# Will this change to a Trainium2 kernel pass its check?

The kernel runs 3 model parts in a row (jina, sd15, granite350) on the 8 cores of one Trainium2 chip. It is written with Tile and Bass and kept as a source tree under src/, which a build step joins into one file. The check builds it, runs it in the instruction-level simulator with the race detector on, and compares the outputs with a reference. The source before the change passes.

## The change

~~~diff
--- a/src/schedule.py
+++ b/src/schedule.py
@@ -75,9 +75,9 @@
     u = j_attend.units(k.jina.crit, 0) + j_attend.units(k.jina.rest, 3)
     steps = (j_attend.scores, j_attend.weigh, j_attend.invert, j_attend.turn, j_attend.mix)
     return [lambda i, *bank, f=f: f(k, u[i], *bank) for f in steps]
-def _keys(k, keys, n, bank, at=0):
-    for _ in range(n):
-        keys.send((bank, at))
+def _keys(k, n, *banks):
+    for i in range(n):
+        k.keys.send(banks[i % len(banks)])
 def _drip(drip, n):
     for _ in range(n):
         next(drip, None)
@@ -87,7 +87,7 @@
     s, x, r, b, c = _units(k)
     k.keys = g_keys.drip(k)
     next(k.keys)
-    turn = lambda n: lambda: _keys(k, k.keys, n, ps.P1, 512)
+    turn = lambda n: lambda: _keys(k, n, (ps.b4, 0), (ps.b5, 0))
     s(0, ps.P0), s(1, ps.P1), x(0, ps.P0), x(1, ps.P1), s(2, ps.P0), r(0), r(1), b(0), x(2, ps.P0)
     c(0), b(1), r(2), c(1), b(2), c(2)
     exchange.scatter(k, crit.mix_in[:], crit.mix[:])
@@ -100,7 +100,9 @@
     exchange.gather(k, k.sd15.cross[:], k.sd15.pack[:], "side")
     ffn.table(k, ffn.TANH)
     j_mixer.add_bias(k, crit)
-    r(3), b(3), s(4, ps.P0), x(4, ps.P0), c(3), turn(6)(), s(5, ps.P0), x(5, ps.P0)
+    r(3), b(3), s(4, ps.P0), x(4, ps.P0), c(3)
+    _keys(k, 6, (ps.P1, 512), (ps.b6, 0))
+    s(5, ps.P0), x(5, ps.P0)
     s_load.feed(k, crit.all)
     g_load.past_keys(k, 1, None)
     banks = (ps.P1[:, 0:512], 0), (ps.P1[:, 512:1024], 1), (ps.b6[:], 2)
@@ -115,7 +117,7 @@
     t, ps, rest, crit = k.sd15, k.ps, k.jina.rest, k.jina.crit
     every, sums = t.all[:, :, 0:160], t.sums[:, :, 0:160]
     s, x, r, b, c = _units(k)
-    turn = lambda n: lambda: _keys(k, k.keys, n, ps.P1, 512)
+    turn = lambda n: lambda: _keys(k, n, (ps.b4, 0), (ps.b5, 0))
     _norm(k, s_own.first_job(k, crit.y_t), turn(2), turn(1))
     exchange.gather(k, every, t.h[:].rearrange(FLAT))
     r(6), b(6), s(7, ps.P0), x(7, ps.P0), c(6), s(8, ps.P0), x(8, ps.P0), r(7), b(7), c(7)
@@ -138,7 +140,7 @@
     s_cross.add_bias(k, "sd15_b_co")
     s_cross.scores(k)
     ffn.table(k, ffn.TANH)
-    _keys(k, k.keys, 2, ps.P0)
+    _keys(k, 2, (ps.b4, 0), (ps.b5, 0))
     s_cross.values(k)
     ffn.table(k, ffn.LOGS)
     s_cross.project(k)
@@ -167,7 +169,7 @@
     drip(6)
     ffn.table(k, ffn.LOGS)
     norm.rms(k, g_project.job(k, "a"))
-    _keys(k, k.keys, 2, ps.P0)
+    _keys(k, 2, (ps.b4, 0), (ps.b5, 0))
     g_project.project(k)
     drip(6)
     ffn.table(k, ffn.TANH)
~~~

## Review

The diff moves key turns of k.keys from the banks P1 and P0 to b4, b5 and b6; the six after c(3) alternate between P1 and b6. The first hunks lie in src/schedule.py. Which calls run between the turn callbacks, and which banks do those calls name?

~~~text
$ cat -n src/schedule.py | sed -n '60,135p'
60	    j_qkv.turn(k)
61	    j_qkv.keys(k)
62	    consts.spread_own(k, ps.b6)
63	    j_attend.gaps(k)
64	    vectors.make(k, 0, ps.b7)
65	    j_load.own(k)
66	    s_load.memory(k)
67	    s_load.own(k, None)
68	    vectors.load(k, name(sd15.VECTORS + granite.VECTORS), "sp")
69	    g_keys.shift_table(k)
70	    s_load.cross(k, None)
71	    j_qkv.project(k)
72	    j_attend.biases(k)
73	    g_load.past_keys(k, 0, None)
74	def _units(k):
75	    u = j_attend.units(k.jina.crit, 0) + j_attend.units(k.jina.rest, 3)
76	    steps = (j_attend.scores, j_attend.weigh, j_attend.invert, j_attend.turn, j_attend.mix)
77	    return [lambda i, *bank, f=f: f(k, u[i], *bank) for f in steps]
78	def _keys(k, keys, n, bank, at=0):
79	    for _ in range(n):
80	        keys.send((bank, at))
81	def _drip(drip, n):
82	    for _ in range(n):
83	        next(drip, None)
84	def _jina(k):
85	    t, ps = k.jina, k.ps
86	    crit = t.crit
87	    s, x, r, b, c = _units(k)
88	    k.keys = g_keys.drip(k)
89	    next(k.keys)
90	    turn = lambda n: lambda: _keys(k, k.keys, n, ps.P1, 512)
91	    s(0, ps.P0), s(1, ps.P1), x(0, ps.P0), x(1, ps.P1), s(2, ps.P0), r(0), r(1), b(0), x(2, ps.P0)
92	    c(0), b(1), r(2), c(1), b(2), c(2)
93	    exchange.scatter(k, crit.mix_in[:], crit.mix[:])
94	    j_mixer.own_rows(k)
95	    s_memory.make(k)
96	    s(3, ps.P0), x(3, ps.P0)
97	    j_mixer.project(k, crit)
98	    _norm(k, j_mixer.job(k, crit, "a"), lambda: warm(k, ps.P1, 3, 512), lambda: warm(k, ps.P1, 2, 512))
99	    exchange.gather(k, crit.all[:], crit.x1_b[:].rearrange(FLAT))
100	    exchange.gather(k, k.sd15.cross[:], k.sd15.pack[:], "side")
101	    ffn.table(k, ffn.TANH)
102	    j_mixer.add_bias(k, crit)
103	    r(3), b(3), s(4, ps.P0), x(4, ps.P0), c(3), turn(6)(), s(5, ps.P0), x(5, ps.P0)
104	    s_load.feed(k, crit.all)
105	    g_load.past_keys(k, 1, None)
106	    banks = (ps.P1[:, 0:512], 0), (ps.P1[:, 512:1024], 1), (ps.b6[:], 2)
107	    ffn.whole(k, j_mixer.net(k, crit), (ps.P1, ps.b6), banks)
108	    ffn.table(k, ffn.LOGS)
109	    exchange.scatter(k, crit.sums[:], crit.all[:])
110	    r(4), r(5), b(4), s(6, ps.P0), x(6, ps.P0), c(4), b(5), c(5)
111	    vectors.make(k, 1, ps.b6)
112	    j_mixer.total(k, crit)
113	    _norm(k, j_mixer.job(k, crit, "m"), turn(2), turn(1))
114	def _sd15(k):
115	    t, ps, rest, crit = k.sd15, k.ps, k.jina.rest, k.jina.crit
116	    every, sums = t.all[:, :, 0:160], t.sums[:, :, 0:160]
117	    s, x, r, b, c = _units(k)
118	    turn = lambda n: lambda: _keys(k, k.keys, n, ps.P1, 512)
119	    _norm(k, s_own.first_job(k, crit.y_t), turn(2), turn(1))
120	    exchange.gather(k, every, t.h[:].rearrange(FLAT))
121	    r(6), b(6), s(7, ps.P0), x(7, ps.P0), c(6), s(8, ps.P0), x(8, ps.P0), r(7), b(7), c(7)
122	    s_own.residual(k, crit.y_t)
123	    s_own.scores(k)
124	    r(8), b(8), c(8)
125	    g_load.weights(k, "q", t.qk)
126	    s_own.values(k)
127	    exchange.scatter(k, sums, every)
128	    exchange.scatter(k, rest.mix_in[:], rest.mix[:], "side")
129	    rows_out.turn(k, crit.y_t, crit.y, 6, 32, ps.P0)
130	    j_mixer.project(k, rest)
131	    norm.center(k, j_mixer.job(k, rest, "a"))
132	    g_load.weights(k, "kvo", t.sums)
133	    s_cross.total(k)
134	    norm.center(k, s_cross.job(k, "c"))
135	    norm.finish(k, j_mixer.job(k, rest, "a"))
~~~

The look showed _keys called directly at line 103 and driven by _norm callbacks at lines 113 and 119, but not which memory each step writes. The next hunks lie after line 135. Which calls surround the two later _keys calls on P0?

~~~text
$ cat -n src/schedule.py | sed -n '135,205p'
135	    norm.finish(k, j_mixer.job(k, rest, "a"))
136	    norm.finish(k, s_cross.job(k, "c"))
137	    exchange.gather(k, rest.all[:], rest.x1_b[:].rearrange(FLAT), "side")
138	    s_cross.add_bias(k, "sd15_b_co")
139	    s_cross.scores(k)
140	    ffn.table(k, ffn.TANH)
141	    _keys(k, k.keys, 2, ps.P0)
142	    s_cross.values(k)
143	    ffn.table(k, ffn.LOGS)
144	    s_cross.project(k)
145	    g_keys.rotation(k)
146	    k.drip = ffn.drip(k, j_mixer.net(k, rest))
147	    drip = lambda n: lambda: _drip(k.drip, n)
148	    _norm(k, s_cross.job(k, "m"), drip(3), drip(3))
149	    exchange.gather(k, every, t.h[:].rearrange(FLAT))
150	    rows_out.send(k, "j_crit", crit.y, 32, 768, k.outs[0][0:256, :])
151	    ffn.table(k, ffn.TANH)
152	    s_cross.add_bias(k, "sd15_b_down")
153	    j_mixer.add_bias(k, rest)
154	    drip(7)()
155	    g_load.past_values(k, 0, 3, t.all)
156	    ffn.whole(k, s_feed.net(k), (ps.P1, ps.b6, ps.b7), ((ps.b7[:], 0), (ps.P1[:, 0:512], 0), (ps.P1[:, 512:1024], 1)))
157	    exchange.scatter(k, sums, every)
158	    drip(12)()
159	    g_load.past_values(k, 3, 4, t.sums)
160	    g_load.weights(k, ("gate", "up", "down"), None)
161	    s_feed.total(k)
162	def _granite(k):
163	    t, ps, rest, crit = k.granite, k.ps, k.jina.rest, k.jina.crit
164	    every, sums = t.all[:, :, 0:128], t.sums[:, :, 0:128]
165	    drip = lambda n: _drip(k.drip, n)
166	    g_project.start(k, k.sd15.y_t)
167	    drip(6)
168	    ffn.table(k, ffn.LOGS)
169	    norm.rms(k, g_project.job(k, "a"))
170	    _keys(k, k.keys, 2, ps.P0)
171	    g_project.project(k)
172	    drip(6)
173	    ffn.table(k, ffn.TANH)
174	    g_attend.scores(k)
175	    drip(5)
176	    g_attend.weights(k)
177	    drip(3)
178	    g_attend.values(k)
179	    rows_out.turn(k, k.sd15.y_t, k.sd15.y, 5, 32, ps.P0)
180	    ffn.table(k, ffn.LOGS)
181	    drip(3)
182	    g_feed.out_project(k)
183	    norm.rms(k, g_project.job(k, "m"))
184	    exchange.gather(k, every, t.h[:].rearrange(FLAT))
185	    drip(60)
186	    exchange.scatter(k, rest.sums[:], rest.all[:], "side")
187	    rows_out.send(k, "s", k.sd15.y, 32, 640, k.outs[1][:, :])
188	    ffn.table(k, ffn.TANH)
189	    ffn.whole(k, g_feed.net(k), (ps.P1, ps.b6, ps.b7), ((ps.b6[:], 0), (ps.b7[:], 0)))
190	    exchange.scatter(k, sums, every)
191	    ffn.table(k, ffn.LOGS)
192	    warm(k, ps.P1, 5)
193	    g_feed.total(k)
194	    rows_out.turn(k, t.y_t, t.y, 8, 16, ps.P1)
195	    rows_out.send(k, "g", t.y, 16, 1024, k.outs[2][:, :], parity=False, stream=None)
196	    j_mixer.total(k, rest)
197	    norm.layer(k, j_mixer.job(k, rest, "m"))
198	    rows_out.turn(k, rest.y_t, rest.y, 6, 64, ps.P0)
199	    rows_out.send(k, "j_rest", rest.y, 64, 768, k.outs[0][256:768, :])
~~~

The look showed k.drip, made by ffn.drip at line 146, open from line 146 past the _keys call at line 170. Banks b4, b5 and b6 now carry key turns. Which lines of src/ name b4, b5, b6, P0, P1 or the key drip?

~~~text
$ grep -rnE '\bb[4-7]\b|def drip|ps\.P[01]\b.*=|\.keys\b.*(send|next)|"P[01]"|= yield|P0 *=|P1 *=|class .*Psum|space="?PSUM' src
src/schedule.py:58:    warm(k, ps.b7, 10)
src/schedule.py:62:    consts.spread_own(k, ps.b6)
src/schedule.py:64:    vectors.make(k, 0, ps.b7)
src/schedule.py:106:    banks = (ps.P1[:, 0:512], 0), (ps.P1[:, 512:1024], 1), (ps.b6[:], 2)
src/schedule.py:107:    ffn.whole(k, j_mixer.net(k, crit), (ps.P1, ps.b6), banks)
src/schedule.py:111:    vectors.make(k, 1, ps.b6)
src/schedule.py:156:    ffn.whole(k, s_feed.net(k), (ps.P1, ps.b6, ps.b7), ((ps.b7[:], 0), (ps.P1[:, 0:512], 0), (ps.P1[:, 512:1024], 1)))
src/schedule.py:189:    ffn.whole(k, g_feed.net(k), (ps.P1, ps.b6, ps.b7), ((ps.b6[:], 0), (ps.b7[:], 0)))
src/common/ffn.py:51:    banks = (ps.P1[:, 0:512], ps.P1[:, 512:1024], ps.b6[:])
src/common/ffn.py:87:def drip(k, net):
src/common/ffn.py:90:        for weights, bank in ((net.gate, ps.b4), (net.up, ps.b5)):
src/common/ffn.py:99:        bank = (ps.b4, ps.b5)[m % 2]
src/common/ffn.py:108:    with Section(k, "ffn_gate", g, q, u, vectors.tile_of(k, f"{net.name}_b_gate"), k.ps.b4) as s:
src/common/ffn.py:109:        _gate(k, s, net, m, k.ps.b4[:], None)
src/common/ffn.py:111:    with Section(k, "ffn_up", *net.tmp[m % len(net.tmp)], net.hid[m], vectors.tile_of(k, f"{net.name}_b_up"), k.ps.b5) as s:
src/common/ffn.py:112:        _up(k, s, net, m, k.ps.b5[:], None, None, None)
src/jina/mixer.py:8:    return (k.ps.P1, k.ps.b6) if p.part.first == 0 else (k.ps.P0, k.ps.b5)
src/jina/attend.py:52:    t, b, b4, b5, pt, diag = k.jina, u.b, k.ps.b4, k.ps.b5, k.jina.pt[u.d], k.jina.diag[u.d]
src/jina/attend.py:56:            last = mm.turn(k, b4[:, at(j)], t.p[b][:, at(j)], diag[:])
src/jina/attend.py:59:        a = s.act(k.act.copy(out=pt[:, 0:512], in_=b4[:]))
src/jina/attend.py:61:            last = mm.turn(k, b5[:, at(j)], t.p[b][:, at(4 + j)], diag[:])
src/jina/attend.py:65:        d = s.dve(k.dve.tensor_copy(out=pt[:, 512:768], in_=b5[:, 0:256]))
src/jina/attend.py:66:        s.out(s.ACT, a, b4)
src/jina/attend.py:67:        s.out(s.DVE, d, b5)
src/jina/attend.py:70:    bank = k.ps.b5 if u.c == 2 else k.ps.b7
src/jina/qkv.py:15:    used = (t.x_t, t.wq, t.wk, t.wv, t.k_ab, t.k_c, t.q_ab, t.q_c, t.v, k.const.vec[0], ps.P0, ps.P1, ps.b4, ps.b5, ps.b6, ps.b7)
src/jina/qkv.py:39:    s.dve(k.dve.tensor_scalar(out=t.k_ab[:], in0=ps.P0[:, 0:768], scalar1=col("jina_b_k", 0, 128), scalar2=None, op0=ALU.add))
src/jina/qkv.py:40:    n = s.pe(_features(k, ps.b4, t.wq, 0, 128, 384))
src/jina/qkv.py:42:    q = s.dve(k.dve.tensor_scalar(out=t.q_ab[:], in0=ps.b4[:, 0:384], scalar1=col("jina_b_q", 0, 128), scalar2=0.125, op0=ALU.add, op1=ALU.mult))
src/jina/qkv.py:45:    s.act(k.act.activation(out=t.k_c[:], in_=ps.P1[0:64, 0:768], func=ACT.Identity, bias=col("jina_b_k", 1, 64)))
src/jina/qkv.py:46:    n = s.pe(_features(k, ps.b5, t.wq, 128, 192, 384))
src/jina/qkv.py:48:    s.dve(k.dve.tensor_scalar(out=t.q_c[:], in0=ps.b5[0:64, 0:384], scalar1=col("jina_b_q", 1, 64), scalar2=0.125, op0=ALU.add, op1=ALU.mult))
src/jina/qkv.py:49:    for i, bank in enumerate((ps.b6, ps.b7, ps.b4)):
src/jina/qkv.py:50:        if bank is ps.b4:
src/sd15/cross.py:19:        z=t.x[:], z_b=t.z_b[:], src=(t.x, t.z_b), bank=k.ps.b6, t=t, tiles=TILES, n=ROWS, dim=D, gain=f"sd15_g_{x}",
src/sd15/cross.py:52:    with Section(k, "s_cross_values", t.cross, t.cross_mix, t.p, t.pt, *t.diag, ps.P1, ps.b6) as s:
src/sd15/cross.py:54:            last = mm.turn(k, ps.b6[:, 128 * g : 128 * g + 128], t.p[:, g, 0:MEM], t.diag[g][:])
src/sd15/cross.py:57:        a = s.act(k.act.copy(out=t.pt[:, 0], in_=ps.b6[:, 0:256]))
src/sd15/memory.py:5:    t, eye, wide, b4 = k.sd15, k.const.eye, k.ps.P0, k.ps.b4
src/sd15/memory.py:6:    with Section(k, "s_memory", t.mem, t.mem_t, t.wck, t.wcv, t.pack, eye, wide, b4) as s:
(62 lines in all)
~~~

The grep showed that ffn.drip at src/common/ffn.py line 87 uses ps.b4 and ps.b5, the banks that the key turns now take. When the drip yields, does it leave an accumulation in b4 or b5 with a matmul group still open?

~~~text
$ cat -n src/common/ffn.py | sed -n '36,114p'
36	    if tanh:
37	        k.dve.wait_ge(s.ACT, tanh)
38	    k.dve.wait_ge(s.DVE, d)
39	    return s.dve(k.dve.scalar_tensor_tensor(out=net.hid[m][0:w, 0:n], in0=u, scalar=1.0, in1=q, op0=ALU.add, op1=ALU.mult))
40	def _silu(k, s, net, m, gate, up, at):
41	    w, n = net.widths[m], net.n
42	    g, _, u = (v[0:w, 0:n] for v in net.tmp[m % len(net.tmp)])
43	    k.act.wait_ge(s.PE, at)
44	    a = s.act(k.act.activation(out=u, in_=gate[0:w], func=ACT.Tanh, scale=0.5))
45	    k.dve.wait_ge(s.ACT, a)
46	    d = s.dve(k.dve.scalar_tensor_tensor(out=g, in0=u, scalar=1.0, in1=gate[0:w], op0=ALU.add, op1=ALU.mult))
47	    k.dve.wait_ge(s.DVE, d)
48	    return s.dve(k.dve.tensor_tensor(out=net.hid[m][0:w, 0:n], in0=g, in1=up[0:w], op=ALU.mult))
49	def whole(k, net, tensors, acc):
50	    ps, n, units = k.ps, net.n, len(net.widths)
51	    banks = (ps.P1[:, 0:512], ps.P1[:, 512:1024], ps.b6[:])
52	    with Section(k, "ffn", *used(k, net, range(units)), net.down, *tensors) as s:
53	        at = []
54	        for m in range(units):
55	            gate, up = banks[m][:, 0:n], banks[m][:, n : 2 * n]
56	            _acc(k, net, net.gate, m, gate)
57	            p = s.pe(_acc(k, net, net.up, m, up))
58	            at.append(_silu(k, s, net, m, gate, up, p) if net.act == "silu" else _up(k, s, net, m, up, p, *_gate(k, s, net, m, gate, p)))
59	        per, done = 512 // n, [0] * len(acc)
60	        for h in range(units):
61	            k.pe.wait_ge(s.DVE, at[h])
62	            for i, (bank, free) in enumerate(acc):
63	                if free > h:
64	                    continue
65	                tiles = range(per * i, min(per * i + per, net.tiles))
66	                for unit in range(done[i], h + 1):
67	                    last = _sums(k, net, unit, tiles, bank)
68	                done[i] = h + 1
69	                if h == units - 1:
70	                    _leave(k, s, net, tiles, bank, s.pe(last), i % 2 == 0)
71	def _sums(k, net, unit, tiles, bank):
72	    n, w = net.n, net.widths[unit]
73	    for i, m in enumerate(tiles):
74	        last = k.pe.matmul(
75	            bank[:, n * i : n * i + n], lhsT=net.down[0:w, unit, 128 * m : 128 * m + 128], rhs=net.hid[unit][0:w, 0:n],
76	            start=unit == 0 and i == 0, stop=unit == len(net.widths) - 1, skip_group_check=True,
77	        )
78	    return last
79	def _leave(k, s, net, tiles, bank, at, on_act):
80	    src = bank[:, 0 : net.n * len(tiles)].rearrange("p (m r i) -> p m r i", m=len(tiles), r=8)
81	    dst = net.out[:, tiles[0] : tiles[-1] + 1]
82	    if at:
83	        (k.act if on_act else k.dve).wait_ge(s.PE, at)
84	    if on_act:
85	        return s.act(k.act.mul(dst, src, 0.5))
86	    return s.dve(k.dve.tensor_scalar(out=dst, in0=src, scalar1=0.5, scalar2=None, op0=ALU.mult))
87	def drip(k, net):
88	    ps = k.ps
89	    for m in range(len(net.widths)):
90	        for weights, bank in ((net.gate, ps.b4), (net.up, ps.b5)):
91	            lo, w = sum(net.widths[:m]), net.widths[m]
92	            for f in range(net.tiles):
93	                with Section(k, "ffn_drip", net.every, weights, bank) as s:
94	                    s.pe(k.pe.matmul(bank[0:w], lhsT=weights[:, f, lo : lo + w], rhs=net.x(f), start=f == 0, stop=f == net.tiles - 1, skip_group_check=True))
95	                yield
96	        _drip_gate(k, net, m)
97	        _drip_up(k, net, m)
98	    for m in range(net.tiles):
99	        bank = (ps.b4, ps.b5)[m % 2]
100	        for unit in range(len(net.widths)):
101	            with Section(k, "ffn_drip", net.hid[unit], net.down, bank) as s:
102	                s.pe(_sums(k, net, unit, (m,), bank[:]))
103	            yield
104	        with Section(k, "ffn_leave", net.every, bank) as s:
105	            _leave(k, s, net, (m,), bank[:], None, m % 2 == 0)
106	def _drip_gate(k, net, m):
107	    g, q, u = net.tmp[m % len(net.tmp)]
108	    with Section(k, "ffn_gate", g, q, u, vectors.tile_of(k, f"{net.name}_b_gate"), k.ps.b4) as s:
109	        _gate(k, s, net, m, k.ps.b4[:], None)
110	def _drip_up(k, net, m):
111	    with Section(k, "ffn_up", *net.tmp[m % len(net.tmp)], net.hid[m], vectors.tile_of(k, f"{net.name}_b_up"), k.ps.b5) as s:
112	        _up(k, s, net, m, k.ps.b5[:], None, None, None)
113	def total(k, parts, out):
114	    return mm.acc(k, out, ((k.const.eye[:], parts[:, r, :]) for r in range(8)))
~~~

The grep named the banks in src/common/ffn.py and src/schedule.py, but no line of the key drip. Where does g_keys come from, and which lines of src/ yield a value or name the shift table?

~~~text
$ grep -rnE 'yield|g_keys|def shift_table|def rotation|k\.keys|class Section' src
src/schedule.py:7:from src.granite import keys as g_keys
src/schedule.py:69:    g_keys.shift_table(k)
src/schedule.py:88:    k.keys = g_keys.drip(k)
src/schedule.py:89:    next(k.keys)
src/schedule.py:90:    turn = lambda n: lambda: _keys(k, k.keys, n, ps.P1, 512)
src/schedule.py:118:    turn = lambda n: lambda: _keys(k, k.keys, n, ps.P1, 512)
src/schedule.py:141:    _keys(k, k.keys, 2, ps.P0)
src/schedule.py:145:    g_keys.rotation(k)
src/schedule.py:170:    _keys(k, k.keys, 2, ps.P0)
src/common/section.py:1:class Section:
src/common/ffn.py:95:                yield
src/common/ffn.py:103:            yield
src/granite/keys.py:8:    bank, at = yield
src/granite/keys.py:11:        with Section(k, "g_keys", past, keys, eye, bank) as s:
src/granite/keys.py:22:        bank, at = yield
src/granite/keys.py:23:def shift_table(k):
src/granite/keys.py:29:def rotation(k):
~~~

The look at src/common/ffn.py showed that lines 90 to 97 keep the gate sums of a unit in b4 until _drip_gate, after all the up matmuls. The second grep placed the key drip in src/granite/keys.py. What does one key turn write into its bank, how wide, and how is it copied out?

~~~text
$ cat -n src/granite/keys.py | sed -n '1,50p'
1	import numpy as np
2	from concourse import mybir
3	from src.common import mm, vectors
4	from src.common.section import Section
5	ALU = mybir.AluOpType
6	def drip(k):
7	    t, eye = k.granite, k.const.eye
8	    bank, at = yield
9	    for i in range(16):
10	        past, keys, first = t.past[i // 4], t.keys[i // 4], 4 * (i % 4)
11	        with Section(k, "g_keys", past, keys, eye, bank) as s:
12	            for j in range(4):
13	                last = mm.turn(k, bank[:, at + 128 * j : at + 128 * j + 128], past[:, first + j, :], eye[:])
14	            n = s.pe(last)
15	            dst, src = keys[:, first : first + 4, :].rearrange("p i c -> p (i c)"), bank[:, at : at + 512]
16	            if i % 2:
17	                k.act.wait_ge(s.PE, n)
18	                s.act(k.act.copy(out=dst, in_=src))
19	            else:
20	                k.dve.wait_ge(s.PE, n)
21	                s.dve(k.dve.tensor_copy(out=dst, in_=src))
22	        bank, at = yield
23	def shift_table(k):
24	    shift = np.zeros((128, 128), np.float32)
25	    for e in range(128):
26	        shift[e, e + 32 if e % 64 < 32 else e - 32] = 1.0 if e % 64 < 32 else -1.0
27	    table = k.nc.inline_tensor(shift, name="shift_table")
28	    k.stream.load("g_load_shift", [(k.granite.shift, k.granite.shift[:], table[:, :])])
29	def rotation(k):
30	    t, c = k.granite, k.const
31	    cos, sin = (vectors.column(k, f"granite350_{x}") for x in ("cos", "sin"))
32	    with Section(k, "g_rotation", t.rot, t.shift, t.q2, c.eye, c.vec[1]) as s:
33	        d = s.dve(k.dve.tensor_scalar(out=t.shift[:], in0=t.shift[:], scalar1=sin, scalar2=None, op0=ALU.mult))
34	        k.dve.wait_ge(s.DVE, d)
35	        s.dve(k.dve.scalar_tensor_tensor(out=t.rot[:], in0=c.eye[:], scalar=cos, in1=t.shift[:], op0=ALU.mult, op1=ALU.add))
36	        s.dve(k.dve.memset(t.q2[:], 0.0))
~~~

Whether a yield leaves sums in b4 hangs on the number of steps taken and on the net's number of tiles and of units. Which lines of src/ define net, its widths and tiles, _norm, and the turn and transpose helpers in mm?

~~~text
$ grep -rnE 'widths|def (_norm|net|turn|job|transpose|flip)\b|^TILES|^(ROWS|DIM|PARTS|FF|HID|UNITS)|psum|PSUM|b4=' src
src/schedule.py:37:def _norm(k, job, gap, rest):
src/common/mm.py:6:def turn(k, out, src, eye):
src/common/arena.py:43:            setattr(self.ps, f"P{i}", nc.alloc_psum_tensor(f"P{i}", [128, 2 * BANK], F32))
src/common/arena.py:45:            setattr(self.ps, f"b{i}", nc.alloc_psum_tensor(f"b{i}", [128, BANK], F32))
src/common/rows_out.py:4:def turn(k, y_t, y, tiles, rows, bank):
src/common/vectors.py:8:        for name, widths in layer:
src/common/vectors.py:9:            rows[name] = (tile, at, widths)
src/common/vectors.py:10:            at += len(widths)
src/common/vectors.py:16:        tile, at, widths = k.vec_rows[name]
src/common/vectors.py:20:        elif len(set(widths)) == 1:
src/common/vectors.py:21:            loads.append((raw, raw[at : at + len(widths), 0 : widths[0]], src[:].rearrange("(a w) -> a w", w=widths[0])))
src/common/vectors.py:23:            for i, w in enumerate(widths):
src/common/ffn.py:14:    lo, w = sum(net.widths[:m]), net.widths[m]
src/common/ffn.py:17:    w, n = net.widths[m], net.n
src/common/ffn.py:29:    w, n = net.widths[m], net.n
src/common/ffn.py:41:    w, n = net.widths[m], net.n
src/common/ffn.py:50:    ps, n, units = k.ps, net.n, len(net.widths)
src/common/ffn.py:72:    n, w = net.n, net.widths[unit]
src/common/ffn.py:76:            start=unit == 0 and i == 0, stop=unit == len(net.widths) - 1, skip_group_check=True,
src/common/ffn.py:89:    for m in range(len(net.widths)):
src/common/ffn.py:91:            lo, w = sum(net.widths[:m]), net.widths[m]
src/common/ffn.py:100:        for unit in range(len(net.widths)):
src/jina/mixer.py:36:def job(k, p, x):
src/jina/mixer.py:49:def net(k, p):
src/jina/mixer.py:53:        name="jina", act="gelu", tiles=TILES, widths=(128, 128, 128), n=8 * p.part.rows, x=lambda f: x[:, f], every=p.all,
src/jina/attend.py:51:def turn(k, u):
src/jina/qkv.py:5:def turn(k):
src/sd15/cross.py:16:def job(k, x):
src/sd15/feed.py:8:def net(k):
src/sd15/feed.py:12:        name="sd15", act="gelu", tiles=TILES, widths=(128, 128, 64), n=256, x=lambda f: x[:, f], every=t.all,
src/granite/feed.py:19:def net(k):
src/granite/feed.py:23:        name="granite350", act="silu", tiles=TILES, widths=(128, 128), n=128, x=lambda f: x[:, f], every=t.all,
src/granite/project.py:7:def job(k, x):
~~~

The look at src/granite/keys.py showed that each turn fills 512 columns of its bank through mm.turn. The grep gave net "jina" three widths of 128 and put mm.turn at src/common/mm.py line 6. Which flags does mm.turn pass?

~~~text
$ cat -n src/common/mm.py | sed -n '1,40p'
1	def acc(k, out, pairs):
2	    pairs = list(pairs)
3	    for i, (a, b) in enumerate(pairs):
4	        last = k.pe.matmul(out, lhsT=a, rhs=b, start=i == 0, stop=i == len(pairs) - 1)
5	    return last
6	def turn(k, out, src, eye):
7	    return k.pe.matmul(out, lhsT=src, rhs=eye, start=True, stop=True)
~~~

The grep placed _norm at src/schedule.py line 37, with two callbacks, gap and rest. How often does _norm call each, and at which point relative to the norm's own work?

~~~text
$ cat -n src/schedule.py | sed -n '20,59p'
20	from src.sd15 import load as s_load
21	from src.sd15 import memory as s_memory
22	from src.sd15 import own as s_own
23	from src.sd15 import plan as s_plan
24	FLAT = "p m r -> p (m r)"
25	def run(tc, ins, outs):
26	    k = Ctx(tc, ins, outs)
27	    k.const = consts.place(k.arena)
28	    k.jina = j_plan.place(k.arena)
29	    k.sd15 = s_plan.place(k.arena, k.jina)
30	    k.granite = g_plan.place(k.arena, k.jina)
31	    k.vec_rows = vectors.table(jina.VECTORS, sd15.VECTORS + granite.VECTORS)
32	    with tc.manual_schedule():
33	        _begin(k)
34	        _jina(k)
35	        _sd15(k)
36	        _granite(k)
37	def _norm(k, job, gap, rest):
38	    norm.center(k, job)
39	    gap()
40	    norm.finish(k, job)
41	    rest()
42	def _begin(k):
43	    name = lambda layer: [n for n, _ in layer]
44	    t, ps = k.jina, k.ps
45	    j_load.keys(k)
46	    consts.make(k)
47	    k.dve.memset(k.sd15.wcq[:, :, 640:688], 0.0)
48	    k.dve.memset(t.wo_c[64:128], 0.0)
49	    for p in (t.crit, t.rest):
50	        k.dve.memset(p.mix[:], 0.0)
51	    k.pid = k.sp.partition_id()
52	    k.parity = k.sp.snap(k.pid & 1)
53	    j_load.positions(k)
54	    consts.load_own(k)
55	    j_load.others(k)
56	    vectors.load(k, name(jina.VECTORS)[:3], "act")
57	    ffn.table(k, ffn.LOGS)
58	    warm(k, ps.b7, 10)
59	    vectors.load(k, name(jina.VECTORS)[3:], "sp")
~~~

The grep showed class Section at src/common/section.py line 1, which both drips use with their bank. Which orders does a Section set between two users of one bank, and does it know that a bank still holds live sums?

~~~text
$ cat -n src/common/section.py | sed -n '1,70p'
1	class Section:
2	    def __init__(self, k, name, *used):
3	        self.used, self.ended, self.done, self.total = used, [], {}, {}
4	        self.PE, self.ACT, self.DVE, self.POOL = k.sems
5	        self._body = k.tc.tile_critical(name=name, done=self.done)
6	    def __enter__(self):
7	        self._body.__enter__()
8	        return self
9	    def __exit__(self, kind, *rest):
10	        if kind is None:
11	            for sem, n in self.total.items():
12	                self.done.setdefault((sem, n), []).extend(t[:] for t in self.used)
13	        return self._body.__exit__(kind, *rest)
14	    def out(self, sem, count, *tensors):
15	        self.done.setdefault((sem, count), []).extend(t[:] for t in tensors)
16	    def _count(self, sem, inst):
17	        inst.then_inc(sem, 1)
18	        self.total[sem] = self.total.get(sem, 0) + 1
19	        return self.total[sem]
20	    def pe(self, inst):
21	        return self._count(self.PE, inst)
22	    def act(self, inst):
23	        return self._count(self.ACT, inst)
24	    def dve(self, inst):
25	        return self._count(self.DVE, inst)
26	    def pool(self, inst):
27	        return self._count(self.POOL, inst)
~~~

The look showed Section hands its tiles to tile_critical and names no accumulation state; _norm calls gap and rest once each; mm.turn passes start and stop True without skip_group_check. Does the simulator source refuse a start in a bank with open sums?

~~~text
$ grep -rnE 'skip_group_check|pending.?group|accumulation.?group|zero.?region' lib/concourse
(library or docs, not printed)
~~~

The grep gave net "jina" at src/jina/mixer.py line 49 three widths of 128, tiles TILES and n of 8 times the part's rows. How many tiles does TILES mean, and which banks do the norms, projections and totals of both parts use?

~~~text
$ cat -n src/jina/mixer.py | sed -n '1,60p'
1	from types import SimpleNamespace
2	from concourse import mybir
3	from src.common import ffn, mm, vectors
4	from src.common.section import Section
5	from src.jina.config import D, EPS, TILES
6	ACT, ALU = mybir.ActivationFunctionType, mybir.AluOpType
7	def banks(k, p):
8	    return (k.ps.P1, k.ps.b6) if p.part.first == 0 else (k.ps.P0, k.ps.b5)
9	def own_rows(k):
10	    t, bank, eye = k.jina, k.ps.P1, k.const.eye
11	    with Section(k, "j_own", t.xo, t.xo_t, bank, eye, k.const.vec[0]) as s:
12	        for m in range(TILES):
13	            last = mm.turn(k, bank[:, 128 * m : 128 * m + 96], t.xo[:, 128 * m : 128 * m + 128], eye[0:96, 0:96])
14	        n = s.pe(last)
15	        k.dve.wait_ge(s.PE, n)
16	        view = bank[:, 0:768].rearrange("p (m r) -> p m r", m=TILES)[:, :, 0:96]
17	        s.dve(k.dve.tensor_tensor(out=t.xo_t[:], in0=view, in1=vectors.columns(k, "jina_b_o", TILES, 96), op=ALU.add))
18	def _added(k, s, p, n, base):
19	    rows = p.part.rows
20	    view = banks(k, p)[0][:, 0 : TILES * rows].rearrange("p (m r) -> p m r", m=TILES)
21	    k.dve.wait_ge(s.PE, n)
22	    for out in (p.z_b, p.z):
23	        d = s.dve(k.dve.tensor_tensor(out=out[:], in0=view, in1=base, op=ALU.add))
24	        s.out(s.DVE, d, out)
25	def project(k, p):
26	    t, rows, half = k.jina, p.part.rows, p.part.half
27	    wide, _ = banks(k, p)
28	    first = 0 if p.part.first == 0 else 32
29	    with Section(k, "j_project", t.wo_ab, t.wo_c, t.xo_t, p.mix_in, wide) as s:
30	        for m in range(TILES):
31	            cols = slice(128 * m, 128 * m + 128)
32	            ab = ((t.wo_ab[:, g, cols], p.mix_in[:, 2 * g : 2 * g + 2, 0:half]) for g in range(4))
33	            c = ((t.wo_c[:, g, cols], p.mix_in[:, 2 * g : 2 * g + 2, half : 2 * half]) for g in range(4))
34	            last = mm.acc(k, wide[:, rows * m : rows * m + rows], (*ab, *c))
35	        _added(k, s, p, s.pe(last), t.xo_t[:, :, first : first + rows])
36	def job(k, p, x):
37	    outs = [(p.x1_b[:], p.x1_b), (p.x1[:], p.x1)] if x == "a" else [(p.y_t[:], p.y_t)]
38	    return SimpleNamespace(
39	        z=p.z[:], z_b=p.z_b[:], src=(p.z, p.z_b), bank=banks(k, p)[1], t=p, tiles=TILES, n=p.part.rows, dim=D,
40	        gain=f"jina_g_{x}", bias=f"jina_b_{x}", eps=EPS, outs=outs,
41	    )
42	def add_bias(k, p):
43	    with Section(k, "j_bias_down", p.x1, k.const.vec[0]) as s:
44	        s.dve(k.dve.tensor_tensor(out=p.x1[:], in0=p.x1[:], in1=vectors.columns(k, "jina_b_down", TILES, p.part.rows), op=ALU.add))
45	def total(k, p):
46	    wide, _ = banks(k, p)
47	    with Section(k, "j_total", p.sums, p.x1, wide, k.const.eye) as s:
48	        _added(k, s, p, s.pe(ffn.total(k, p.sums, wide[:, 0 : TILES * p.part.rows])), p.x1[:])
49	def net(k, p):
50	    t = k.jina
51	    x = p.all[:].rearrange("p r (m i) -> p m r i", m=TILES)
52	    return SimpleNamespace(
53	        name="jina", act="gelu", tiles=TILES, widths=(128, 128, 128), n=8 * p.part.rows, x=lambda f: x[:, f], every=p.all,
54	        gate=t.w_gate, up=t.w_up, down=t.w_down, tmp=p.big, hid=p.hid, out=x,
55	    )
~~~

The mixer look showed 768 columns in steps of 128, so TILES is 6. The grep in lib/ pointed to a flag in the stub bass_primitives_rust.pyi line 729 and to kernel and numerics lines, but showed no line that decides whether a start over open sums is refused; that stays open. Does the check report wrong values at the keys step of src/schedule.py line 170?

## Verdict

1. The change moves ten key turns of src/granite/keys.py lines 9-22 from P1 and P0 to b4 and b5; the six of line 103 alternate between P1, where three stay, and b6. The number of turns is unchanged: 6+3+3+2+2 = 16.
2. Line 103: the norm of line 98 is finished, so b6 holds no norm sums. Line 113: the bank of the crit norm is b6 (mixer.py line 8). Line 119: the b4 to b7 grep printed 40 of its 62 lines and none of src/sd15/own.py, so the bank of that norm was not seen. Line 141: the rest norm, in b5, ends at line 135. Those turns look sound.
3. Line 170 lies inside k.drip, opened at line 146. Steps taken before it: 3+3 (line 148), 7 (154), 12 (158), 6 (167) = 31. Each unit takes 12 matmuls (two banks, TILES 6), so 31 = 24 + 7.
4. At that point unit 2 has its whole gate sum in b4, unread until _drip_gate (ffn.py line 96), and the first of six up matmuls in b5.
5. The two turns overwrite 512 columns of both banks with start=True (mm.py line 7). Before, P0 kept them apart. A Section lists its tiles in done= but names nothing that would preserve the sums.
6. The first up product in b5 is lost, and the gate reads transposed keys. A third of the hidden units is wrong, which reaches the j_rest output. No race: Sections likely order PE, ACT and DVE through the bank.
7. Open: a group check on mm.turn could refuse this, since it passes no skip flag, while the drip's matmuls do. NaN is unlikely, as the keys are finite.

Forecast: wrong values.

## The check

~~~text
tile_stack_jina_sd15_granite350.py: 35 modules, 1491 lines
Relative error of output 0 in the simulator: 4.049e-01
Relative error of output 1 in the simulator: 7.103e-03
Relative error of output 2 in the simulator: 7.402e-03
E   AssertionError: relative error 4.049176e-01 > 2e-2 in output 0
E   assert 0.40491764884568 < 0.02
1 failed
~~~

## Finding the cause

The check answered with wrong values in output 0 alone, at 4.049e-01, as the verdict held for the jina rows. One possible cure gives the line 170 turns banks that the drip leaves alone. Which banks do the granite project and feed files use around it?

~~~text
$ grep -rnE 'ps\b|bank|wide' src/granite
src/granite/feed.py:12:    t, bank = k.granite, k.ps.P1
src/granite/feed.py:13:    with Section(k, "g_out", t.wo, t.mix, t.x, bank) as s:
src/granite/feed.py:15:            last = mm.acc(k, bank[:, B * m : B * m + B], ((t.wo[:, f, 128 * m : 128 * m + 128], t.mix[:, f, :]) for f in range(TILES)))
src/granite/feed.py:18:        s.dve(k.dve.scalar_tensor_tensor(out=t.x[:].rearrange("p m b -> p (m b)"), **_added(k, bank[:, 0:FLAT])))
src/granite/feed.py:27:    t, bank = k.granite, k.ps.P1
src/granite/feed.py:28:    with Section(k, "g_total", t.sums, t.x, t.y_t, k.const.eye, bank) as s:
src/granite/feed.py:29:        n = s.pe(ffn.total(k, t.sums[:, :, 0:FLAT], bank[:, 0:FLAT]))
src/granite/feed.py:31:        s.dve(k.dve.scalar_tensor_tensor(out=t.y_t[:].rearrange("p m b -> p (m b)"), **_added(k, bank[:, 0:FLAT])))
src/granite/project.py:10:        z=t.x[:], src=(t.x,), bank=k.ps.b6, t=t, tiles=TILES, n=B, dim=D, gain=f"granite350_g_{x}", eps=EPS, outs=[(t.h[:], t.h)]
src/granite/project.py:18:    t, ps = k.granite, k.ps
src/granite/project.py:19:    one, two = ps.P1[:, 0:512], ps.P1[:, 512:1024]
src/granite/project.py:20:    used = (t.h, t.wq, t.wk, t.wv, t.qkv, t.rot, t.q2, t.k_new, t.v_new, t.prod, ps.P1, ps.b6)
src/granite/project.py:30:        m = s.pe(k.pe.matmul(ps.b6[:, 0 : 10 * B], lhsT=t.rot[:], rhs=t.qkv[:, 0:10, :], start=True, stop=True))
src/granite/project.py:38:            act = s.act(k.act.copy(out=pair(t.q2[upper(a), a], 1), in_=heads(ps.b6[upper(1), 0 : 8 * B], 8)))
src/granite/project.py:40:            act = s.act(k.act.copy(out=pair(t.k_new[:], w), in_=heads(ps.b6[upper(w), 8 * B : 10 * B], 2)))
src/granite/attend.py:9:    ps = k.ps
src/granite/attend.py:11:        scores=ps.b7, new=ps.b6[0:64, 0:COLS], turned=ps.P1[:, 0:512], rows=ps.P1[:, 512:514], sums=ps.P1[0:64, 768:1024],
src/granite/attend.py:12:        mix=ps.P1[:, 0:512].rearrange("p (a i g) -> p a i g", a=2, g=4),
src/granite/attend.py:15:    t, ps, c, v = k.granite, k.ps, k.const, _views(k)
src/granite/attend.py:16:    with Section(k, "g_scores", *t.keys, t.q2, t.prod, t.st, *t.diag, t.low, t.high, c.eye, c.ones, ps.P1, ps.b6, ps.b7) as s:
src/granite/attend.py:35:    t, ps, c, v = k.granite, k.ps, k.const, _views(k)
src/granite/attend.py:36:    with Section(k, "g_weights", *t.diag, t.pt, t.p_new, c.ones, ps.b6, ps.b7) as s:
src/granite/attend.py:52:    with Section(k, "g_values", *t.values, t.pt, t.p_new, t.inv, t.add, t.odd, t.v_new, t.mix, c.ones, k.ps.P1) as s:
src/granite/keys.py:8:    bank, at = yield
src/granite/keys.py:11:        with Section(k, "g_keys", past, keys, eye, bank) as s:
src/granite/keys.py:13:                last = mm.turn(k, bank[:, at + 128 * j : at + 128 * j + 128], past[:, first + j, :], eye[:])
src/granite/keys.py:15:            dst, src = keys[:, first : first + 4, :].rearrange("p i c -> p (i c)"), bank[:, at : at + 512]
src/granite/keys.py:22:        bank, at = yield
~~~

The grep in src/granite lists the banks by file. Which lines stand around the keys step as it now stands in src/schedule.py?

~~~text
$ cat -n src/schedule.py | sed -n '136,182p'
136	    norm.center(k, s_cross.job(k, "c"))
137	    norm.finish(k, j_mixer.job(k, rest, "a"))
138	    norm.finish(k, s_cross.job(k, "c"))
139	    exchange.gather(k, rest.all[:], rest.x1_b[:].rearrange(FLAT), "side")
140	    s_cross.add_bias(k, "sd15_b_co")
141	    s_cross.scores(k)
142	    ffn.table(k, ffn.TANH)
143	    _keys(k, 2, (ps.b4, 0), (ps.b5, 0))
144	    s_cross.values(k)
145	    ffn.table(k, ffn.LOGS)
146	    s_cross.project(k)
147	    g_keys.rotation(k)
148	    k.drip = ffn.drip(k, j_mixer.net(k, rest))
149	    drip = lambda n: lambda: _drip(k.drip, n)
150	    _norm(k, s_cross.job(k, "m"), drip(3), drip(3))
151	    exchange.gather(k, every, t.h[:].rearrange(FLAT))
152	    rows_out.send(k, "j_crit", crit.y, 32, 768, k.outs[0][0:256, :])
153	    ffn.table(k, ffn.TANH)
154	    s_cross.add_bias(k, "sd15_b_down")
155	    j_mixer.add_bias(k, rest)
156	    drip(7)()
157	    g_load.past_values(k, 0, 3, t.all)
158	    ffn.whole(k, s_feed.net(k), (ps.P1, ps.b6, ps.b7), ((ps.b7[:], 0), (ps.P1[:, 0:512], 0), (ps.P1[:, 512:1024], 1)))
159	    exchange.scatter(k, sums, every)
160	    drip(12)()
161	    g_load.past_values(k, 3, 4, t.sums)
162	    g_load.weights(k, ("gate", "up", "down"), None)
163	    s_feed.total(k)
164	def _granite(k):
165	    t, ps, rest, crit = k.granite, k.ps, k.jina.rest, k.jina.crit
166	    every, sums = t.all[:, :, 0:128], t.sums[:, :, 0:128]
167	    drip = lambda n: _drip(k.drip, n)
168	    g_project.start(k, k.sd15.y_t)
169	    drip(6)
170	    ffn.table(k, ffn.LOGS)
171	    norm.rms(k, g_project.job(k, "a"))
172	    _keys(k, 2, (ps.b4, 0), (ps.b5, 0))
173	    g_project.project(k)
174	    drip(6)
175	    ffn.table(k, ffn.TANH)
176	    g_attend.scores(k)
177	    drip(5)
178	    g_attend.weights(k)
179	    drip(3)
180	    g_attend.values(k)
181	    rows_out.turn(k, k.sd15.y_t, k.sd15.y, 5, 32, ps.P0)
182	    ffn.table(k, ffn.LOGS)
~~~

TILES of jina was derived from the 768 columns of src/jina/mixer.py and not printed. The count of drip steps depends on it. What value do the config files of src/ give to TILES?

~~~text
$ grep -rnE 'TILES\b.*=|rows=' src
src/common/vectors.py:35:def column(k, name, i=0, rows=128):
src/jina/config.py:2:D, TILES, HIDDEN, HEAD = 768, 6, 384, 64
src/jina/mixer.py:17:        s.dve(k.dve.tensor_tensor(out=t.xo_t[:], in0=view, in1=vectors.columns(k, "jina_b_o", TILES, 96), op=ALU.add))
src/jina/mixer.py:20:    view = banks(k, p)[0][:, 0 : TILES * rows].rearrange("p (m r) -> p m r", m=TILES)
src/jina/mixer.py:39:        z=p.z[:], z_b=p.z_b[:], src=(p.z, p.z_b), bank=banks(k, p)[1], t=p, tiles=TILES, n=p.part.rows, dim=D,
src/jina/mixer.py:44:        s.dve(k.dve.tensor_tensor(out=p.x1[:], in0=p.x1[:], in1=vectors.columns(k, "jina_b_down", TILES, p.part.rows), op=ALU.add))
src/jina/mixer.py:53:        name="jina", act="gelu", tiles=TILES, widths=(128, 128, 128), n=8 * p.part.rows, x=lambda f: x[:, f], every=p.all,
src/sd15/cross.py:19:        z=t.x[:], z_b=t.z_b[:], src=(t.x, t.z_b), bank=k.ps.b6, t=t, tiles=TILES, n=ROWS, dim=D, gain=f"sd15_g_{x}",
src/sd15/cross.py:25:        s.dve(k.dve.tensor_tensor(out=t.x[:], in0=t.x[:], in1=vectors.columns(k, name, TILES, ROWS), op=ALU.add))
src/sd15/config.py:2:D, TILES, HEADS, WIDTH, ROWS, KEYS, MEM = 640, 5, 8, 80, 32, 256, 128
src/sd15/feed.py:12:        name="sd15", act="gelu", tiles=TILES, widths=(128, 128, 64), n=256, x=lambda f: x[:, f], every=t.all,
src/sd15/feed.py:20:        s.dve(k.dve.tensor_tensor(out=t.y_t[:], in0=bank[:, 0:FLAT].rearrange("p (m r) -> p m r", m=TILES), in1=t.x[:], op=ALU.add))
src/sd15/own.py:11:        z=rows, z_b=rows, src=(y0,), bank=k.ps.b6, t=t, tiles=TILES, n=ROWS, dim=D, gain="sd15_g_a", bias="sd15_b_a", eps=EPS,
src/sd15/own.py:17:        s.dve(k.dve.tensor_tensor(out=t.x[:], in0=y0[:, 0:TILES, :], in1=vectors.columns(k, "sd15_b_o", TILES, ROWS), op=ALU.add))
src/sd15/own.py:19:    return k.sd15.all[:, :, 0 : TILES * ROWS].rearrange("p r (m i) -> p m r i", m=TILES)
src/granite/config.py:2:D, TILES, B, KV, GROUP, HEADS, HEAD, PAST, PAIRS = 1024, 8, 16, 4, 4, 16, 64, 256, 64
src/granite/feed.py:23:        name="granite350", act="silu", tiles=TILES, widths=(128, 128), n=128, x=lambda f: x[:, f], every=t.all,
src/granite/project.py:10:        z=t.x[:], src=(t.x,), bank=k.ps.b6, t=t, tiles=TILES, n=B, dim=D, gain=f"granite350_g_{x}", eps=EPS, outs=[(t.h[:], t.h)]
src/granite/attend.py:11:        scores=ps.b7, new=ps.b6[0:64, 0:COLS], turned=ps.P1[:, 0:512], rows=ps.P1[:, 512:514], sums=ps.P1[0:64, 768:1024],
~~~

The config line gives jina TILES as 6, which confirms the count; granite's project names P1 and b6 and its scores name b7. The patch may turn the last two keys in P0 and b7. Does g_scores write b7 afresh before it reads it?

~~~text
$ cat -n src/granite/attend.py | sed -n '8,50p'
8	def _views(k):
9	    ps = k.ps
10	    return SimpleNamespace(
11	        scores=ps.b7, new=ps.b6[0:64, 0:COLS], turned=ps.P1[:, 0:512], rows=ps.P1[:, 512:514], sums=ps.P1[0:64, 768:1024],
12	        mix=ps.P1[:, 0:512].rearrange("p (a i g) -> p a i g", a=2, g=4),
13	    )
14	def scores(k):
15	    t, ps, c, v = k.granite, k.ps, k.const, _views(k)
16	    with Section(k, "g_scores", *t.keys, t.q2, t.prod, t.st, *t.diag, t.low, t.high, c.eye, c.ones, ps.P1, ps.b6, ps.b7) as s:
17	        out = v.scores[:, 0:512].rearrange("p (a b h) -> p a b h", a=2, b=B)
18	        for i in range(PAIRS):
19	            b, h = divmod(i, KV)
20	            heads = slice(4 * h, 4 * h + 4)
21	            last = k.pe.matmul(out[:, :, b, heads], lhsT=t.keys[i // 16][:, i % 16, :], rhs=t.q2[:, :, b, heads], start=i == 0, stop=False, skip_group_check=True)
22	        n = s.pe(last)
23	        k.act.wait_ge(s.PE, n)
24	        a = s.act(k.act.copy(out=t.st[:], in_=v.scores[:]))
25	        for g in range(2):
26	            k.pe.matmul(v.rows[:, g : g + 1], lhsT=t.prod[:, 128 * g : 128 * g + 128], rhs=c.ones[0:64, 0:1], start=True, stop=True)
27	        k.pe.matmul(v.new, lhsT=c.ones[0:64, 0:64], rhs=t.prod[:], start=True, stop=False, skip_group_check=True)
28	        k.pe.wait_ge(s.ACT, a)
29	        for g in range(2):
30	            for parity in range(2):
31	                at = 256 * parity + 128 * g
32	                last = mm.turn(k, v.turned[:, 256 * g + 128 * parity :][:, 0:128], t.st[:, at : at + 128], c.eye[:])
33	        _maxima(k, s, s.pe(last), v.turned, v.rows)
34	def weights(k):
35	    t, ps, c, v = k.granite, k.ps, k.const, _views(k)
36	    with Section(k, "g_weights", *t.diag, t.pt, t.p_new, c.ones, ps.b6, ps.b7) as s:
37	        for g in range(2):
38	            for parity in range(2):
39	                at = 256 * parity + 128 * g
40	                last = k.pe.matmul(v.scores[:, at : at + 128], lhsT=c.ones[:], rhs=t.diag[g][:], start=False, stop=True, skip_group_check=True)
41	        n = s.pe(last)
42	        for g in range(2):
43	            last = k.pe.matmul(v.new[:, 128 * g : 128 * g + 128], lhsT=c.ones[:, 0:64], rhs=t.diag[g][:], start=False, stop=True, skip_group_check=True)
44	        m = s.pe(last)
45	        k.act.wait_ge(s.PE, n)
46	        a = s.act(k.act.activation(out=t.pt[:].rearrange("p a b h -> p (a b h)"), in_=v.scores[:], func=ACT.Exp, scale=SCALE))
47	        s.out(s.ACT, a, t.pt)
48	        k.act.wait_ge(s.PE, m)
49	        s.act(k.act.activation(out=t.p_new[:], in_=v.new, func=ACT.Exp, scale=SCALE))
50	def values(k):
~~~

Banks P0 and b7 are candidates for the turns at src/schedule.py line 172. Which other lines of src/ name P0 or b7, so that sums still alive in either at line 172 can be seen?

~~~text
$ grep -rnE 'ps\.(P0|b7)\b' src
src/schedule.py:58:    warm(k, ps.b7, 10)
src/schedule.py:64:    vectors.make(k, 0, ps.b7)
src/schedule.py:91:    s(0, ps.P0), s(1, ps.P1), x(0, ps.P0), x(1, ps.P1), s(2, ps.P0), r(0), r(1), b(0), x(2, ps.P0)
src/schedule.py:96:    s(3, ps.P0), x(3, ps.P0)
src/schedule.py:103:    r(3), b(3), s(4, ps.P0), x(4, ps.P0), c(3)
src/schedule.py:105:    s(5, ps.P0), x(5, ps.P0)
src/schedule.py:112:    r(4), r(5), b(4), s(6, ps.P0), x(6, ps.P0), c(4), b(5), c(5)
src/schedule.py:123:    r(6), b(6), s(7, ps.P0), x(7, ps.P0), c(6), s(8, ps.P0), x(8, ps.P0), r(7), b(7), c(7)
src/schedule.py:131:    rows_out.turn(k, crit.y_t, crit.y, 6, 32, ps.P0)
src/schedule.py:158:    ffn.whole(k, s_feed.net(k), (ps.P1, ps.b6, ps.b7), ((ps.b7[:], 0), (ps.P1[:, 0:512], 0), (ps.P1[:, 512:1024], 1)))
src/schedule.py:181:    rows_out.turn(k, k.sd15.y_t, k.sd15.y, 5, 32, ps.P0)
src/schedule.py:191:    ffn.whole(k, g_feed.net(k), (ps.P1, ps.b6, ps.b7), ((ps.b6[:], 0), (ps.b7[:], 0)))
src/schedule.py:200:    rows_out.turn(k, rest.y_t, rest.y, 6, 64, ps.P0)
src/jina/mixer.py:8:    return (k.ps.P1, k.ps.b6) if p.part.first == 0 else (k.ps.P0, k.ps.b5)
src/jina/attend.py:70:    bank = k.ps.b5 if u.c == 2 else k.ps.b7
src/jina/qkv.py:7:    with Section(k, "j_turn_x", *t.x, t.x_t, k.const.eye, k.ps.P0, k.ps.P1) as s:
src/jina/qkv.py:11:    with Section(k, "j_keys", t.x_t, t.wk, k.ps.P0) as s:
src/jina/qkv.py:12:        s.pe(_features(k, k.ps.P0, t.wk, 0, 128, 768))
src/jina/qkv.py:15:    used = (t.x_t, t.wq, t.wk, t.wv, t.k_ab, t.k_c, t.q_ab, t.q_c, t.v, k.const.vec[0], ps.P0, ps.P1, ps.b4, ps.b5, ps.b6, ps.b7)
src/jina/qkv.py:21:        bank = (k.ps.P0, k.ps.P1)[i % 2]
src/jina/qkv.py:39:    s.dve(k.dve.tensor_scalar(out=t.k_ab[:], in0=ps.P0[:, 0:768], scalar1=col("jina_b_k", 0, 128), scalar2=None, op0=ALU.add))
src/jina/qkv.py:49:    for i, bank in enumerate((ps.b6, ps.b7, ps.b4)):
src/sd15/memory.py:5:    t, eye, wide, b4 = k.sd15, k.const.eye, k.ps.P0, k.ps.b4
src/sd15/own.py:42:    used = (t.all, t.wo, t.v_t, t.v, t.p, t.pt, *t.diag, t.mix, k.const.eye, ps.P1, ps.b6, ps.b7)
src/sd15/own.py:46:            last = mm.turn(k, ps.b7[:, WIDTH * i : WIDTH * i + WIDTH], t.v_t[:, 128 * i : 128 * i + 128], k.const.eye[0:WIDTH, 0:WIDTH])
src/sd15/own.py:49:        s.act(k.act.copy(out=t.v[:].rearrange("p i e -> p (i e)"), in_=ps.b7[:, 0 : 2 * WIDTH]))
src/sd15/own.py:62:        mix = ps.b7[0:WIDTH, 0:KEYS]
src/granite/attend.py:11:        scores=ps.b7, new=ps.b6[0:64, 0:COLS], turned=ps.P1[:, 0:512], rows=ps.P1[:, 512:514], sums=ps.P1[0:64, 768:1024],
src/granite/attend.py:16:    with Section(k, "g_scores", *t.keys, t.q2, t.prod, t.st, *t.diag, t.low, t.high, c.eye, c.ones, ps.P1, ps.b6, ps.b7) as s:
src/granite/attend.py:36:    with Section(k, "g_weights", *t.diag, t.pt, t.p_new, c.ones, ps.b6, ps.b7) as s:
~~~

The greps answered: P0 is next written at src/schedule.py line 181, and b7 is next used by g_scores, which starts it afresh at src/granite/attend.py line 21. Neither is used by the drip. Does moving the two turns of src/schedule.py line 172 to P0 and b7 bring output 0 under the limit?

The check names output 0 with relative error 4.049e-01; outputs 1 and 2 stay near 7e-03. The drip from src/schedule.py line 148 takes 3+3+7+12+6 = 31 steps before line 172. With TILES 6 a unit takes 12 steps, so 31 = 24 + 7: the gate sums of unit 2 stand complete in b4 and the first of its six up sums in b5 (src/common/ffn.py lines 90-95), while _drip_gate at line 96 has not read b4. The change made line 172 turn two keys in b4 and b5; mm.turn passes start=True, and the four calls of one key turn overwrite 512 columns. The first up product in b5 is lost, and the gate is computed from turned keys, so hidden unit 2 of the jina rest rows is wrong.

~~~diff
--- a/src/schedule.py
+++ b/src/schedule.py
@@ -169,7 +169,7 @@
     drip(6)
     ffn.table(k, ffn.LOGS)
     norm.rms(k, g_project.job(k, "a"))
-    _keys(k, 2, (ps.b4, 0), (ps.b5, 0))
+    _keys(k, 2, (ps.P0, 0), (ps.b7, 0))
     g_project.project(k)
     drip(6)
     ffn.table(k, ffn.TANH)
~~~

The check likely passes: the sums in b4 and b5 survive the turns, output 0 falls to about the level of outputs 1 and 2, near 7e-03, and those two stay as they are. The two turns keep separate banks, as the change intended.

~~~text
tile_stack_jina_sd15_granite350.py: 35 modules, 1491 lines
Relative error of output 0 in the simulator: 3.980e-03
Relative error of output 1 in the simulator: 7.103e-03
Relative error of output 2 in the simulator: 7.402e-03
1 passed
~~~

## Why

The change made the two key turns just before g_project.project in src/schedule.py use b4 and b5, the banks of ffn.drip in src/common/ffn.py. By then 31 drip steps had been taken, 24 for two units and 7 for the third: its finished gate sums stood in b4, still unread by _drip_gate, and its first up product in b5. Each turn overwrote 512 columns. Output 0 failed at 4.049e-01; with only these two turns moved to P0 and b7, it passed at 3.980e-03. Both banks moved together, so the runs do not separate the damage in b4 from that in b5. In these runs, key turns in b4 and b5 amid the drip's unfinished third unit failed, while turns there before ffn.drip was created, and turns outside those banks during it, held.

Read before the verdict: src/schedule.py:60-135, src/schedule.py:135-205, src/common/ffn.py:36-114, src/granite/keys.py:1-50, src/common/mm.py:1-40, src/schedule.py:20-59, src/common/section.py:1-70, src/jina/mixer.py:1-60.
